# Will this change to a Trainium2 kernel pass its check?

The kernel runs 3 model parts in a row (electra, cnx2, lstm) on the 8 cores of one Trainium2 chip. It is written with Tile and Bass and kept as a source tree under src/, which a build step joins into one file. The check builds it, runs it in the instruction-level simulator with the race detector on, and compares the outputs with a reference. The source before the change passes.

## The change

~~~diff
--- a/src/common/lines.py
+++ b/src/common/lines.py
@@ -1,13 +1,15 @@
 from contextlib import contextmanager
+from src.common.waits import Waits
 class Line:
     def __init__(self, tc, name, step=1, fresh=False):
         self.sem, self.step, self.n, self.name = tc.alloc_semaphore(name, fresh=fresh), step, 0, name
+        self.wait = Waits(self.sem)
     def __call__(self, inst):
         inst.then_inc(self.sem, self.step)
         self.n += self.step
         return self.n
     def hold(self, engine, mark):
-        engine.wait_ge(self.sem, mark)
+        self.wait(engine, mark)
 class Section:
     def __init__(self, env, done):
         self.env, self.done_at, self.board, self.credit, self.settled = env, done, {}, {}, set()
--- a/src/common/stream.py
+++ b/src/common/stream.py
@@ -1,3 +1,4 @@
+from src.common.waits import Waits
 RING = 16
 LOADED = 16
 class Load:
@@ -5,7 +6,7 @@
         self.name, self.dst, self.src = name, dst, src
 class Stream:
     def __init__(self, env):
-        self.env, self.at, self.own, self.here = env, 0, 0, {}
+        self.env, self.at, self.own, self.here, self.waits = env, 0, 0, {}, {}
         self.ring = [env.tc.alloc_semaphore(f"load{i}") for i in range(RING)]
     def issue(self, s, loads, gate=None):
         eng = self.env.nc.sync
@@ -15,7 +16,7 @@
             slot, turn = self.at % RING, self.at // RING
             self.at += 1
             if turn:
-                eng.wait_ge(self.ring[slot], LOADED * turn)
+                self.wait(eng, self.ring[slot], LOADED * turn)
             self.start(s, eng, load, self.ring[slot], LOADED * (turn + 1))
     def issue_groups(self, s, eng, *groups):
         for group in groups:
@@ -23,6 +24,8 @@
             sem = self.env.tc.alloc_semaphore(f"own{self.own}")
             for load in group:
                 self.start(s, eng, load, sem, LOADED * len(group))
+    def wait(self, engine, sem, count):
+        self.waits.setdefault(sem.num, Waits(sem))(engine, count)
     def start(self, s, eng, load, sem, count):
         eng.dma_start(out=load.dst, in_=load.src).then_inc(sem, LOADED)
         self.here.setdefault(load.name, []).append((sem, count))
@@ -37,5 +40,5 @@
         for name in names:
             last = {sem.num: (sem, count) for sem, count in self.here[name][:first]}
             for sem, count in last.values():
-                engine.wait_ge(sem, count)
+                self.wait(engine, sem, count)
 
--- /dev/null
+++ b/src/common/waits.py
@@ -0,0 +1,8 @@
+class Waits:
+    def __init__(self, sem):
+        self.sem, self.passed = sem, {}
+    def __call__(self, engine, count):
+        if self.passed.get(engine.engine, 0) < count:
+            self.passed[engine.engine] = count
+            engine.wait_ge(self.sem, count)
+
--- a/src/lstm/layer.py
+++ b/src/lstm/layer.py
@@ -12,7 +12,7 @@
 FILL = {
     0: "rows 0, spin 6", 1: "rows 1, columns, spin 6", 2: "rows 2, bias, gain 0 6, spin 2", 3: "sums 0 6, gain 6 12, spin 2", 4: "0.project, spin 2, 0.flip",
     5: "sums 6 12, spin 2", 6: "0.up 0 12", 7: "0.turn, spin 1, 0.down 0 1", 8: "0.down 2, 1.project", 9: "1.flip, spin 5", 10: "0.total, spin 3",
-    11: "1.up 0 6, 2.project 0",
+    11: "1.up 0 6, 2.project 0, spin 4",
 }
 LEE = {1: "y0", 2: "y0", 3: "y0", 4: "y0", 5: "0.share_x", 9: "0.share_parts", 10: "1.share_x", 11: "0.share_out"}
 TAIL = """2.project 1, 1.up 6 9, 2.flip, 2.share_x, sqrt, 1.up 9 12, spin 3, 1.turn, 1.down 0, 2.up 0 6, 1.down 1, 2.up 6 12, 1.down 2, 1.share_parts,
--- a/src/lstm/post.py
+++ b/src/lstm/post.py
@@ -166,7 +166,7 @@
                 mm = nc.tensor.matmul(ps, lhsT=a["l_hid"][:, i, m, 0:r], rhs=a["l_wmdown"][:, m, 512 * n:512 * n + 512], start=m == 0, stop=m == 2)
             m = s.pe(mm)
             out = a["l_psend"][0:r, i, 512 * n:512 * n + 512]
-            if n == 1:
+            if n:
                 s.pe.hold(nc.scalar, m)
                 mark = (s.act, s.act(nc.scalar.activation(out, ps, Act.Copy)))
             else:
~~~

## Review

The diff makes Line.hold in src/common/lines.py skip a wait when the same engine has already passed an equal or higher count on the semaphore. This read starts from that hunk: who calls Line and hold, and does anything clear, reset or reuse a semaphore whose passed counts stay in the Waits record?

~~~text
$ cat -n src/common/lines.py | sed -n '1,75p'
1	from contextlib import contextmanager
2	class Line:
3	    def __init__(self, tc, name, step=1, fresh=False):
4	        self.sem, self.step, self.n, self.name = tc.alloc_semaphore(name, fresh=fresh), step, 0, name
5	    def __call__(self, inst):
6	        inst.then_inc(self.sem, self.step)
7	        self.n += self.step
8	        return self.n
9	    def hold(self, engine, mark):
10	        engine.wait_ge(self.sem, mark)
11	class Section:
12	    def __init__(self, env, done):
13	        self.env, self.done_at, self.board, self.credit, self.settled = env, done, {}, {}, set()
14	        self.pe, self.act, self.dve, self.pool = env.lines
15	    def done(self, line, mark, *names):
16	        whole = [self.env.arena[n][:] if isinstance(n, str) else self.env.arena.pair_of(n) for n in names]
17	        self.done_at.setdefault((line.sem, mark), []).extend(whole)
18	    def settle(self, engine, *keep):
19	        last, kept = {}, {line.sem.num for line in (*self.env.lines, *keep)}
20	        for line in self.env.transfers:
21	            if line.n and line.sem.num not in kept:
22	                last[line.sem.num] = (line.sem, line.n)
23	                self.settled.add(line.sem.num)
24	        for sem, mark in self.env.stream.ends():
25	            last[sem.num] = (sem, mark)
26	        for sem, mark in last.values():
27	            engine.wait_ge(sem, mark)
28	        dropped = [self.done_at.pop(key) for key in list(self.done_at) if key[0].num in last]
29	        listed = {t.tensor.name for tensors in self.done_at.values() for t in tensors}
30	        bare = {t.tensor.name: t for tensors in dropped for t in tensors if t.tensor.name not in listed}
31	        self.done_at.setdefault((self.pe.sem, self.pe.n), []).extend(bare.values())
32	    def close_lines(self):
33	        for line in (*self.env.lines, *self.env.transfers):
34	            if line.n and line.sem.num not in self.settled:
35	                self.done_at.setdefault((line.sem, line.n), [])
36	    def note(self, name, *marks):
37	        self.board[name] = marks
38	    def need(self, engine, *names):
39	        for name in names:
40	            for line, mark in self.board[name]:
41	                line.hold(engine, mark)
42	    def meet(self, *engines):
43	        for engine in engines:
44	            for line in self.env.lines:
45	                line.hold(engine, line.n)
46	    def give(self, bank, line, mark):
47	        self.credit[bank] = (line, mark)
48	    def take(self, bank):
49	        if bank in self.credit:
50	            line, mark = self.credit.pop(bank)
51	            line.hold(self.env.nc.tensor, mark)
52	        return self.env.arena.banks[bank[0]][:, bank[1], :]
53	@contextmanager
54	def section(env, name):
55	    done = {}
56	    with env.tc.tile_critical(name=name, done=done):
57	        sec = Section(env, done)
58	        yield sec
59	        sec.close_lines()
~~~

Lines 9-10 and 18-52 of src/common/lines.py show hold reached from need, meet and take, while settle waits directly and outside the new record; no clear stands there. This grep asks which places in src/ create lines or sections, hold, clear or wait, so that every wait the new record can drop is listed.

~~~text
$ grep -rnE 'Line\(|alloc_semaphore|section\(|wait_ge|sem_clear|\.clear|reset|fresh|\.hold\(|free_sem|release|If\(|For|loop|Stream\(|wait\(' src
src/electra/layer.py:6:    env.stream.hold(env.nc.sync, "e_x", first=1)
src/electra/rows.py:14:    env.stream.hold(nc.tensor, "e_rows")
src/electra/rows.py:20:        s.pe.hold(nc.scalar, s.pe(mm))
src/electra/rows.py:30:        s.pe.hold(nc.vector, parts[h][1])
src/electra/rows.py:35:            dve.hold(nc.vector, m)
src/electra/rows.py:38:    dve.hold(nc.tensor, m)
src/electra/rows.py:41:    dve.hold(nc.vector, m)
src/electra/rows.py:50:    env.stream.hold(nc.tensor, "e_wo", "e_res")
src/electra/rows.py:65:    s.dve.hold(nc.gpsimd, marks[-1])
src/electra/rows.py:68:    pool.hold(nc.gpsimd, m)
src/electra/leave.py:12:        dve.hold(nc.tensor, marks[k])
src/electra/leave.py:16:            pe.hold(nc.scalar, m)
src/electra/leave.py:19:            pe.hold(nc.vector, m)
src/electra/leave.py:21:    act.hold(nc.vector, act.n)
src/electra/leave.py:22:    dve.hold(nc.vector, dve.n)
src/electra/ffn.py:18:        dve.hold(nc.tensor, marks[k])
src/electra/ffn.py:22:            pe.hold(nc.scalar, m)
src/electra/ffn.py:25:            pe.hold(nc.vector, m)
src/electra/ffn.py:31:        line.hold(nc.tensor, m)
src/electra/ffn.py:32:    env.stream.hold(nc.tensor, "e_brow")
src/electra/ffn.py:36:        env.stream.hold(nc.tensor, "e_wup", first=g + 1)
src/electra/ffn.py:43:        pe.hold(nc.scalar, mark)
src/electra/ffn.py:56:        env.stream.hold(nc.tensor, "e_wdown", first=half + 1)
src/electra/ffn.py:60:                s.act.hold(nc.tensor, hid[k // GROUP])
src/electra/ffn.py:65:    s.dve.hold(nc.gpsimd, marks[-1])
src/electra/ffn.py:67:    pool.hold(nc.gpsimd, m)
src/electra/attend.py:24:        pe.hold(nc.vector, scored[n])
src/electra/attend.py:27:        dve.hold(nc.scalar, peaked[n])
src/electra/attend.py:29:            pe.hold(nc.scalar, turned[n - 2])
src/electra/attend.py:36:        act.hold(nc.vector, expd[n])
src/electra/attend.py:37:        dve.hold(nc.vector, dve(nc.vector.reciprocal(total, total)))
src/electra/attend.py:42:        dve.hold(nc.tensor, normed[n])
src/electra/attend.py:46:        pe.hold(nc.scalar, turned[n])
src/electra/attend.py:48:            pe.hold(nc.scalar, mixed[n - 2])
src/electra/attend.py:54:        act.hold(nc.tensor, copied[n])
src/electra/attend.py:61:        pe.hold(nc.vector, mixed[n])
src/electra/attend.py:86:            dve.hold(nc.gpsimd, kept[2])
src/electra/attend.py:87:            pool.hold(nc.gpsimd, zeros)
src/electra/attend.py:89:    dve.hold(nc.gpsimd, kept[TILES - 1])
src/electra/qkv.py:20:            pe.hold(nc.vector, mark)
(156 lines in all)
~~~

The list was cut at 40 of 156 lines, all holds in src/electra, so it did not show the creators. This narrower grep asks where lines, semaphores, sections and streams are made and which direct waits, clears or branches stand in src/ outside hold.

~~~text
$ grep -rnE 'Line\(|alloc_semaphore|tile_critical|wait_ge|clear|fresh|Stream\(|tc\.(If|For|loop)|barrier|import.*(Line|Stream)|with section|\.passed|Waits' src
src/schedule.py:26:    with section(env, "main") as s:
src/common/lines.py:3:    def __init__(self, tc, name, step=1, fresh=False):
src/common/lines.py:4:        self.sem, self.step, self.n, self.name = tc.alloc_semaphore(name, fresh=fresh), step, 0, name
src/common/lines.py:10:        engine.wait_ge(self.sem, mark)
src/common/lines.py:27:            engine.wait_ge(sem, mark)
src/common/lines.py:56:    with env.tc.tile_critical(name=name, done=done):
src/common/stream.py:9:        self.ring = [env.tc.alloc_semaphore(f"load{i}") for i in range(RING)]
src/common/stream.py:18:                eng.wait_ge(self.ring[slot], LOADED * turn)
src/common/stream.py:23:            sem = self.env.tc.alloc_semaphore(f"own{self.own}")
src/common/stream.py:40:                engine.wait_ge(sem, count)
src/common/env.py:2:from src.common.lines import Line
src/common/env.py:3:from src.common.stream import Stream
src/common/env.py:9:        self.lines = [Line(tc, n) for n in ("pe", "act", "dve", "pool")]
src/common/env.py:11:        self.stream = Stream(self)
src/common/exchange.py:1:from src.common.lines import Line
src/common/exchange.py:6:        self.arrived = Line(env.tc, f"{name}_in", ARRIVED, fresh=True)
src/common/exchange.py:10:        self.sent = Line(env.tc, f"{self.name}_out{len(self.outs) or ''}", env.nc.gpsimd.remote_dma_broadcast_local_sem_inc)
~~~

The diff passes the fresh argument of alloc_semaphore on unchanged, and the new record trusts that counts never fall; this grep asks where the libraries define alloc_semaphore, tile_critical and the clearing of semaphores.

~~~text
$ grep -rnE 'def (alloc_semaphore|tile_critical|wait_ge|sem_clear|free_semaphore|.*critical.*)|fresh' lib/concourse
(library or docs, not printed)
~~~

src/schedule.py:26 is the one section, and the direct waits are in src/common/lines.py and src/common/stream.py; no clear appears in src/. The src grep also shows two Lines in src/common/exchange.py with remote counts. Who increments arrived and sent?

~~~text
$ cat -n src/common/exchange.py | sed -n '1,60p'
1	from src.common.lines import Line
2	ARRIVED = 16
3	class Mail:
4	    def __init__(self, env, name, renew=False):
5	        self.name, self.renew, self.outs = name, renew, []
6	        self.arrived = Line(env.tc, f"{name}_in", ARRIVED, fresh=True)
7	        env.transfers.append(self.arrived)
8	        self.own(env)
9	    def own(self, env):
10	        self.sent = Line(env.tc, f"{self.name}_out{len(self.outs) or ''}", env.nc.gpsimd.remote_dma_broadcast_local_sem_inc)
11	        self.outs.append(self.sent)
12	        env.transfers.append(self.sent)
13	    def send(self, env, dst, src, kind, pattern, **sizes):
14	        if self.renew and self.sent.n:
15	            self.own(env)
16	        env.nc.gpsimd.remote_dma_broadcast_einops(dst, src, self.arrived.sem, self.sent.sem, sizes=sizes or None, **{kind: pattern})
17	        self.arrived.n += ARRIVED
18	        self.sent.n += self.sent.step
19	        return self.arrived.n
20	    def close(self, s, dst, src):
21	        s.done(self.arrived, self.arrived.n, *dst)
22	        for sent in self.outs:
23	            s.done(sent, sent.n, *src)
24	def hello(env, s):
25	    a, mail = env.arena, Mail(env, "hello")
26	    s.need(env.nc.gpsimd, "half")
27	    mail.send(env, a["hello"][:].rearrange("p (r f) -> p r f", f=1), a["half"][0:1, 0:1], "repeat", "R p f -> S p R f")
28	    mail.close(s, ["hello"], ["half"])
~~~

The alloc grep pointed to lib/concourse/tile_rust.pyi:734-751 and 847-849; it said fresh takes an id outside a poison set. The post.py hunk changes the test n == 1 to n. What values does n take at lines 156-189 of src/lstm/post.py, and on which engines do those holds stand?

~~~text
$ cat -n src/lstm/post.py | sed -n '128,195p'
128	        self.need(nc.vector, "scale")
129	        s.need(nc.vector, "l_sums")
130	        self.before("turned", nc.vector, 2)
131	        z, mv = a["l_zf"][0:r, :], a["l_mv"][0:r, i, :]
132	        m2 = s.dve(nc.vector.scalar_tensor_tensor(out=z, in0=a["l_sums"][0:r, :], scalar=mv[:, 0:1], in1=ps, op0=Op.mult, op1=Op.add))
133	        s.give(self.banks["up"], s.dve, m2)
134	        s.dve.hold(nc.vector, m2)
135	        z = s.dve(nc.vector.tensor_scalar_mul(a["l_z"][0:r, i, :], z, mv[:, 2:3]))
136	        self.note("z", (s.dve, z))
137	        s.done(s.pe, m, "l_X", "l_wmup")
138	        s.done(s.dve, z, "l_z", "l_zf", "l_mv", "l_sums")
139	    def turn(self):
140	        a, nc, s, r, i = self.a, self.nc, self.s, self.r, self.ring
141	        ps = s.take(self.banks["turn"])[:, 0:3 * r].rearrange("p (m r) -> p m r", m=3)
142	        self.need(nc.tensor, "z")
143	        for m in range(3):
144	            mm = transpose(self.env, ps[:, m, :], a["l_z"][0:r, i, 128 * m:128 * m + 128], a["ident"][0:r, 0:r])
145	        mark = s.pe(mm)
146	        self.note("turned", (s.pe, mark))
147	        s.pe.hold(nc.scalar, mark)
148	        s.need(nc.scalar, "l_bmup")
149	        self.before("hid_read", nc.scalar, 2)
150	        for m in range(3):
151	            h = s.act(nc.scalar.activation(a["l_hid"][:, i, m, 0:r], ps[:, m, :], Act.Relu, bias=a["l_bmup"][:, m:m + 1]))
152	            self.note(f"hid{m}_", (s.act, h))
153	        s.give(self.banks["turn"], s.act, h)
154	        s.done(s.pe, mark, "l_z", "ident")
155	        s.done(s.act, h, "l_hid", "l_bmup")
156	    def down(self, *ns):
157	        a, nc, s, r, i = self.a, self.nc, self.s, self.r, self.ring
158	        self.env.stream.hold(nc.tensor, "l_wmdown")
159	        for e in (nc.scalar, nc.vector):
160	            self.before("p_sent", e, 2)
161	        for n in ns:
162	            bank = self.banks["down"][n]
163	            ps = s.take(bank)[0:r, :]
164	            for m in range(3):
165	                self.need(nc.tensor, f"hid{m}_")
166	                mm = nc.tensor.matmul(ps, lhsT=a["l_hid"][:, i, m, 0:r], rhs=a["l_wmdown"][:, m, 512 * n:512 * n + 512], start=m == 0, stop=m == 2)
167	            m = s.pe(mm)
168	            out = a["l_psend"][0:r, i, 512 * n:512 * n + 512]
169	            if n == 1:
170	                s.pe.hold(nc.scalar, m)
171	                mark = (s.act, s.act(nc.scalar.activation(out, ps, Act.Copy)))
172	            else:
173	                s.pe.hold(nc.vector, m)
174	                mark = (s.dve, s.dve(nc.vector.tensor_copy(out=out, in_=ps)))
175	            self.note(f"part{n}_", mark)
176	            s.give(bank, *mark)
177	        self.note("hid_read", (s.pe, m))
178	        s.done(s.pe, s.pe.n, "l_hid", "l_wmdown")
179	        s.done(s.act, s.act.n, "l_psend")
180	        s.done(s.dve, s.dve.n, "l_psend")
181	    def share_parts(self):
182	        r = self.r
183	        for n in range(3):
184	            self.need(self.nc.gpsimd, f"part{n}_")
185	        m = self.p_mail.send(self.env, self.a["l_precv"][0:r, self.g, :, :], self.a["l_psend"][0:r, self.ring, :], "rearrange", "R p (S f) -> S p R f")
186	        self.note("precv", (self.p_mail.arrived, m))
187	        self.s.done(self.p_mail.arrived, m, "l_precv")
188	        self.note("p_sent", (self.p_mail.sent, self.p_mail.sent.n))
189	        self.s.done(self.p_mail.sent, self.p_mail.sent.n, "l_psend")
190	    def total(self):
191	        a, nc, s, g, r = self.a, self.nc, self.s, self.g, self.r
192	        ps = s.take(self.banks["total"])[0:r, 0:UNITS]
193	        self.bias(ps, "l_bmd")
194	        self.need(nc.tensor, "precv")
195	        for k in range(8):
~~~

The earlier grep listed waits and sections, and left open where FILL is consumed. The diff adds spin 4 to FILL 11 in src/lstm/layer.py. What does spin emit, on which engine, with what tile and semaphore, and who reads LEE and TAIL?

~~~text
$ cat -n src/lstm/layer.py | sed -n '1,80p'
1	from concourse import mybir
2	from src.common import tables
3	from src.common.exchange import Mail
4	from src.common.pe import linger, spin
5	from src.electra import leave
6	from src.lstm import prepare, rows
7	from src.lstm.config import STEPS, TILES
8	from src.lstm.last import Last
9	from src.lstm.post import Post
10	from src.lstm.recur import Recurrence
11	Act = mybir.ActivationFunctionType
12	FILL = {
13	    0: "rows 0, spin 6", 1: "rows 1, columns, spin 6", 2: "rows 2, bias, gain 0 6, spin 2", 3: "sums 0 6, gain 6 12, spin 2", 4: "0.project, spin 2, 0.flip",
14	    5: "sums 6 12, spin 2", 6: "0.up 0 12", 7: "0.turn, spin 1, 0.down 0 1", 8: "0.down 2, 1.project", 9: "1.flip, spin 5", 10: "0.total, spin 3",
15	    11: "1.up 0 6, 2.project 0",
16	}
17	LEE = {1: "y0", 2: "y0", 3: "y0", 4: "y0", 5: "0.share_x", 9: "0.share_parts", 10: "1.share_x", 11: "0.share_out"}
18	TAIL = """2.project 1, 1.up 6 9, 2.flip, 2.share_x, sqrt, 1.up 9 12, spin 3, 1.turn, 1.down 0, 2.up 0 6, 1.down 1, 2.up 6 12, 1.down 2, 1.share_parts,
19	    2.finish, 1.total, 1.share_out, 2.total"""
20	RESIDUAL = {1: 0, 2: 1, 7: 2}
21	STORES = {6: "e_y0all", 7: "l_y1r"}
22	class Stages:
23	    def __init__(self, env, s, posts, y0):
24	        self.env, self.s, self.posts, self.share = env, s, posts, y0
25	    def __call__(self, names):
26	        for name, *args in (n.split() for n in names.split(",") if n.strip()):
27	            tile, _, what = name.rpartition(".")
28	            getattr(self.posts[int(tile)] if tile else self, what)(*map(int, args))
29	    def spin(self, n):
30	        spin(self.env, self.s, (1, 0), n)
31	    def rows(self, t):
32	        rows.turn(self.env, self.s, t)
33	    def columns(self):
34	        prepare.mlp_columns(self.env, self.s)
35	    def bias(self):
36	        prepare.mlp_bias(self.env, self.s)
37	    def gain(self, a, b):
38	        prepare.mlp_gain(self.env, self.s, range(a, b))
39	    def sums(self, a, b):
40	        prepare.mlp_sums(self.env, self.s, range(a, b), (2, 1))
41	    def sqrt(self):
42	        tables.warm(self.env, self.s, Act.Sqrt)
43	    def y0(self):
44	        self.share.quarter(self.s)
45	def run(env, s, behind_y1, loads):
46	    env.stream.issue(s, behind_y1, gate=s.board["y1_sent"][0])
47	    mails = {n: Mail(env, f"l_{n}") for n in ("x0", "x1", "p0", "p1", "p2", "o0", "o1", "o2")}
48	    posts = [(Last if g == 2 else Post)(env, s, g, steps, mails[f"x{g % 2}"], mails[f"p{g}"], mails[f"o{g}"]) for g, steps in enumerate(TILES)]
49	    rec, y0 = Recurrence(env, s), leave.Share(env)
50	    stages = Stages(env, s, posts, y0)
51	    tables.warm(env, s, Act.Sigmoid)
52	    rows.gather(env, s)
53	    for i in range(STEPS):
54	        step(env, s, rec, posts, i, stages)
55	        env.stream.issue(s, loads[i] if i < len(loads) else [], gate=(s.dve, rec.copied))
56	        if i in STORES:
57	            s.done(s.dve, rec.copied, STORES[i])
58	    rec.close()
59	    rec.mails[(STEPS - 1) % 2].arrived.hold(env.nc.tensor, rec.arrived[STEPS])
60	    stages(TAIL)
61	    s.settle(env.nc.scalar, *(p.o_mail.arrived for p in posts), y0.mail.arrived)
62	    return posts
63	def step(env, s, rec, posts, i, stages):
64	    nc = env.nc
65	    if i == 0:
66	        env.stream.hold(nc.tensor, "l_bin", "l_wback")
67	        s.need(nc.tensor, "l_start", "l_win")
68	        rec.bias(0)
69	        rec.gates_h(0, stop=False)
70	        s.need(nc.tensor, "y1t_first0")
71	        rec.gates_x(0, range(0, 3))
72	        s.need(nc.tensor, "y1t_first1")
73	        rec.ready = s.pe(rec.gates_x(0, range(3, 6), stop=True))
74	        s.need(nc.tensor, "y1t")
75	    else:
76	        rec.gates_h(i)
77	        for e in (nc.vector, nc.gpsimd):
78	            rec.mails[(i - 1) % 2].arrived.hold(e, rec.arrived[i])
79	        next(p for p in posts if i - 1 in p.steps).keep(i - 1)
80	        stages(LEE.get(i, ""))
~~~

src/lstm/layer.py:29-30 sends spin to bank (1, 0), and lines 15-19 leave 1.up and 2.project unfinished between step 11 and TAIL. down in post.py:161-176 moves n = 2 from vector to scalar. Does Post place up, project or another open sum in bank (1, 0)?

~~~text
$ cat -n src/lstm/post.py | sed -n '1,80p'
1	from concourse import bass, mybir
2	from concourse.alu_op_type import AluOpType as Op
3	from src.common import norm
4	from src.common.pe import transpose
5	from src.lstm.config import BATCH, EPS, MID, SLOTS, UNITS, weight_slot
6	Act = mybir.ActivationFunctionType
7	HALF = UNITS // 2
8	RINGS = {"project": (3, 1), "flip": (2, 0), "up": (3, 0), "turn": (2, 1), "down": ((3, 0), (2, 0), (2, 1)), "total": (3, 1)}
9	class Post:
10	    banks, root = RINGS, "pool"
11	    def __init__(self, env, s, g, steps, x_mail, p_mail, o_mail):
12	        self.env, self.s, self.g, self.a, self.nc, self.steps = env, s, g, env.arena, env.nc, steps
13	        self.r, self.ring = BATCH * len(steps), g % 2
14	        self.x_mail, self.p_mail, self.o_mail = x_mail, p_mail, o_mail
15	    def note(self, key, *marks):
16	        self.s.note(f"{key}{self.g}", *marks)
17	    def need(self, engine, *keys):
18	        self.s.need(engine, *(f"{key}{self.g}" for key in keys))
19	    def before(self, key, engine, n=1):
20	        if self.g >= n:
21	            self.s.need(engine, f"{key}{self.g - n}")
22	    def residual(self):
23	        a, g, r, row = self.a, self.g, self.r, BATCH * self.steps[0]
24	        rows = slice(row % 128, row % 128 + r)
25	        src = a["l_y1r"][rows, row // 128, bass.ds(self.env.pid["pool"] % 4 * UNITS, UNITS)]
26	        self.s.need(self.nc.gpsimd, f"l_y1r{row // 128}")
27	        self.before("xo_made", self.nc.gpsimd, 2)
28	        if rows.start:
29	            self.s.pool.hold(self.nc.gpsimd, self.s.pool.n)
30	        self.note("xres", (self.s.pool, self.s.pool(self.nc.gpsimd.tensor_copy(out=a["l_xres"][0:r, self.ring, :], in_=src))))
31	        if rows.start:
32	            self.s.pool.hold(self.nc.gpsimd, self.s.pool.n)
33	        self.s.done(self.s.pool, self.s.pool.n, "l_xres")
34	    def bias(self, ps, name, cols=slice(0, UNITS)):
35	        a = self.a
36	        self.env.stream.hold(self.nc.tensor, name)
37	        self.nc.tensor.matmul(ps, lhsT=a["ones"][0:1, 0:ps.shape[0]], rhs=a[name][:, cols], start=True, stop=False)
38	    def keep(self, step):
39	        a, s, k = self.a, self.s, BATCH * self.steps.index(step)
40	        if k == 0:
41	            self.before("kept_read", self.nc.vector)
42	        m = s.dve(self.nc.vector.tensor_copy(out=a["l_tr"][:, :, k:k + BATCH], in_=a["l_hT"][:, step + 1, :].rearrange("p (c b) -> p c b", b=BATCH)))
43	        self.note("kept", (s.dve, m))
44	        s.done(s.dve, m, "l_tr", "l_hT")
45	    def project(self, part=None):
46	        a, nc, s, g, r = self.a, self.nc, self.s, self.g, self.r
47	        bank, xo = self.banks["project"], a["l_xo"][0:r, g, :]
48	        ps = (a.banks[bank[0]][:, bank[1], :] if part else s.take(bank))[:, 0:UNITS]
49	        if part:
50	            out, h = ps[r - BATCH:r, :], lambda c: a["l_hT"][:, self.steps[-1] + 1, BATCH * c:BATCH * c + BATCH]
51	        else:
52	            n = r if part is None else r - BATCH
53	            out, h = ps[0:n, :], lambda c: a["l_tr"][:, c, 0:n]
54	            self.need(nc.tensor, "kept")
55	        self.env.stream.hold(nc.tensor, "l_wo")
56	        self.bias(out, "l_bo")
57	        for c in range(SLOTS):
58	            mm = nc.tensor.matmul(out, lhsT=h(c), rhs=a["l_wo"][:, weight_slot(c), :], start=False, stop=c == SLOTS - 1)
59	        m = s.pe(mm)
60	        self.note("kept_read", (s.pe, m))
61	        if part == 0:
62	            return
63	        s.pe.hold(nc.vector, m)
64	        self.need(nc.vector, "xres")
65	        self.before("flipped", nc.vector, 2)
66	        self.before("x_sent", nc.vector, 2)
67	        x = [s.dve(nc.vector.tensor_tensor(out=out, in0=ps[0:r, :], in1=a["l_xres"][0:r, self.ring, :], op=Op.add)) for out in (a["l_xs"][0:r, self.ring, :], xo)]
68	        s.give(bank, s.dve, x[1])
69	        self.note("xs", (s.dve, x[0]))
70	        self.note("xo_made", (s.dve, x[1]))
71	        s.dve.hold(nc.vector, x[1])
72	        st = s.dve(nc.vector.bn_stats(out=a["l_st"][0:r, self.ring, :], in_=xo))
73	        self.note("st", (s.dve, st))
74	        s.done(s.pe, m, "l_hT", "l_tr", "l_wo", "l_bo", "ones")
75	        s.done(s.dve, st, "l_xres", "l_xo", "l_st", "l_xs")
76	    def flip(self):
77	        a, nc, s, r = self.a, self.nc, self.s, self.r
78	        ps, xs = s.take(self.banks["flip"]), a["l_xs"][0:r, self.ring, :]
79	        self.need(nc.tensor, "xs")
80	        for h in range(2):
~~~

src/lstm/layer.py:4 imports spin from src/common/pe.py. For the added spin 4, the open question is what it writes and what it waits for; this grep asks for the body of that file.

~~~text
$ grep -rnE . src/common/pe.py
1:def spin(env, s, bank, n):
2:    a, ps = env.arena, s.take(bank)
3:    for _ in range(n):
4:        for j in range(4):
5:            env.nc.tensor.matmul(ps[32 * j:32 * j + 32, :], lhsT=a["ones"][:, 0:32], rhs=a["zeros"][:], start=True, stop=True)
6:def linger(env, s, bank, sent, n):
7:    sent[0].hold(env.nc.tensor, sent[1])
8:    spin(env, s, bank, n)
9:def transpose(env, out, src, ident):
10:    return env.nc.tensor.matmul(out, lhsT=src, rhs=ident, start=True, stop=True)
~~~

src/common/pe.py:1-5 shows spin overwrites its whole bank with start=True products and gives no mark; RINGS puts up in (3, 0) and project in (3, 1), but layer.py:48 builds tile 2 with Last. Following that name from layer.py:8: in which bank does 2.project 0 leave its sums?

~~~text
$ cat -n src/lstm/last.py | sed -n '1,75p'
1	from concourse import mybir
2	from concourse.alu_op_type import AluOpType as Op
3	from src.common.exchange import Mail
4	from src.common.pe import linger, transpose
5	from src.lstm.config import SLOTS, UNITS
6	from src.lstm.post import HALF, Post
7	Act = mybir.ActivationFunctionType
8	BLOCK = 64
9	class Last(Post):
10	    banks = {"project": (0, 0), "flip": (0, 1), "up": (0, 0), "turn": ((1, 1), (0, 1), (1, 1)), "down": ((3, 0), (2, 0), (2, 1)), "total": ((3, 1), (0, 0))}
11	    root = "act"
12	    def __init__(self, *args):
13	        super().__init__(*args)
14	        self.second = Mail(self.env, "l_x2")
15	    def share_x(self):
16	        a, env, r, i = self.a, self.env, self.r, self.ring
17	        x, xT = self.X(), a["l_xT"][:, i, :, :].rearrange("p h r -> p (h r)")
18	        half = lambda mail, h: mail.send(env, x[:, 6 * h:6 * h + 6, :], xT[:, r * h:r * h + r], "repeat", "R (k q) f -> S (q R) k f", k=6, q=16)
19	        self.need(self.nc.gpsimd, "xT", "st")
20	        half(self.x_mail, 0)
21	        m = self.x_mail.send(env, a["l_stall"][0:r, i, :, :], a["l_st"][0:r, i, :], "repeat", "R p f -> S p R f")
22	        self.note("x", (self.x_mail.arrived, m))
23	        self.note("x_sent", (self.x_mail.sent, self.x_mail.sent.n))
24	        self.note("xb", (self.second.arrived, half(self.second, 1)))
25	    def up(self, first, end):
26	        a, nc, s, bank, x = self.a, self.nc, self.s, self.banks["up"], self.X()
27	        if first == 0:
28	            self.scale()
29	            linger(self.env, s, (1, 0), s.board[f"x_sent{self.g}"][0], 2)
30	        else:
31	            self.need(nc.tensor, "xb")
32	        self.need(nc.tensor, "x")
33	        ps = (s.take(bank) if first == 0 else a.banks[bank[0]][:, bank[1], :])[0:self.r, 0:384]
34	        for k in range(first, end):
35	            mm = nc.tensor.matmul(ps, lhsT=x[:, k, :], rhs=a["l_wmup"][:, k, :], start=k == 0, stop=k == SLOTS - 1)
36	        if end == SLOTS:
37	            self.note("up", (s.pe, s.pe(mm)))
38	            s.done(s.pe, s.pe.n, "l_X", "l_wmup")
39	    def finish(self):
40	        a, nc, s, r, i = self.a, self.nc, self.s, self.r, self.ring
41	        ps, mv = a.banks[self.banks["up"][0]][0:r, self.banks["up"][1], :], a["l_mv"][0:r, i, :]
42	        cols = [slice(128 * m, 128 * m + 128) for m in range(3)]
43	        self.need(nc.vector, "up", "scale")
44	        self.before("turned", nc.vector, 2)
45	        self.before("hid_read", nc.scalar, 2)
46	        for e in (nc.scalar, nc.vector):
47	            self.before("p_sent", e, 2)
48	        s.need(nc.vector, "l_sums")
49	        z = []
50	        for c in cols:
51	            zf = s.dve(nc.vector.scalar_tensor_tensor(out=a["l_zf"][0:r, c], in0=a["l_sums"][0:r, c], scalar=mv[:, 0:1], in1=ps[:, c], op0=Op.mult, op1=Op.add))
52	            s.dve.hold(nc.vector, zf)
53	            z.append(s.dve(nc.vector.tensor_scalar_mul(a["l_z"][0:r, i, c], a["l_zf"][0:r, c], mv[:, 2:3])))
54	        s.give(self.banks["up"], s.dve, zf)
55	        hid = [self.hidden(m, cols[m], z[m]) for m in range(2)]
56	        self.env.stream.hold(nc.tensor, "l_wmdown")
57	        banks = [s.take(bank)[0:r, :] for bank in self.banks["down"]]
58	        for m in range(3):
59	            if m == 1:
60	                hid.append(self.hidden(2, cols[2], z[2]))
61	            s.act.hold(nc.tensor, hid[m])
62	            w = a["l_wmdown"][:, m, :].rearrange("p (s n f) -> p n s f", s=8, n=3)
63	            for n in range(3):
64	                mm = nc.tensor.matmul(banks[n].rearrange("p (s f) -> p s f", s=8), lhsT=a["l_hid"][:, i, m, 0:r], rhs=w[:, n], start=m == 0, stop=m == 2)
65	                if m == 2:
66	                    self.leave(n, banks[n], s.pe(mm))
67	        s.done(s.pe, s.pe.n, "l_hid", "l_wmdown", "l_z", "ident")
68	        s.done(s.act, s.act.n, "l_hid", "l_bmup", "l_psend")
69	        s.done(s.dve, s.dve.n, "l_z", "l_zf", "l_mv", "l_sums", "l_psend")
70	    def hidden(self, m, cols, z):
71	        a, nc, s, r, bank = self.a, self.nc, self.s, self.r, self.banks["turn"][m]
72	        ps = s.take(bank)[:, 0:r]
73	        s.dve.hold(nc.tensor, z)
74	        s.pe.hold(nc.scalar, s.pe(transpose(self.env, ps, a["l_z"][0:r, self.ring, cols], a["ident"][0:r, 0:r])))
75	        s.need(nc.scalar, "l_bmup")
~~~

src/lstm/last.py:10 puts 2.project in bank (0, 0) and post.py:8 puts 1.up in (3, 0), so neither open sum lies in spin's bank (1, 0). Which code in src/lstm otherwise places, takes or gives banks, in particular the recurrence, and where does step 11 run FILL?

~~~text
$ grep -rnE '\(1, ?[01]\)|banks\[1\]|banks = |take\(|give\(|FILL|^STEPS|^TILES|bank =|stages\(|rec\.' src/lstm
src/lstm/recur.py:23:        self.s.take((0, i % 2))
src/lstm/recur.py:44:        s.give((0, i % 2), s.act, self.out_gate)
src/lstm/recur.py:52:        oT, cT = s.take((1, 1)).bitcast(BF16)[0:V, 0:128], s.take((1, 0))[0:V, 0:128]
src/lstm/recur.py:61:        s.give((1, 0), s.act, t)
src/lstm/recur.py:65:        s.give((1, 1), s.dve, m)
src/lstm/config.py:1:STEPS, BATCH, H = 12, 32, 1536
src/lstm/config.py:6:TILES = (range(0, 4), range(4, 8), range(8, 12))
src/lstm/layer.py:12:FILL = {
src/lstm/layer.py:30:        spin(self.env, self.s, (1, 0), n)
src/lstm/layer.py:55:        env.stream.issue(s, loads[i] if i < len(loads) else [], gate=(s.dve, rec.copied))
src/lstm/layer.py:57:            s.done(s.dve, rec.copied, STORES[i])
src/lstm/layer.py:58:    rec.close()
src/lstm/layer.py:59:    rec.mails[(STEPS - 1) % 2].arrived.hold(env.nc.tensor, rec.arrived[STEPS])
src/lstm/layer.py:60:    stages(TAIL)
src/lstm/layer.py:68:        rec.bias(0)
src/lstm/layer.py:69:        rec.gates_h(0, stop=False)
src/lstm/layer.py:71:        rec.gates_x(0, range(0, 3))
src/lstm/layer.py:73:        rec.ready = s.pe(rec.gates_x(0, range(3, 6), stop=True))
src/lstm/layer.py:76:        rec.gates_h(i)
src/lstm/layer.py:78:            rec.mails[(i - 1) % 2].arrived.hold(e, rec.arrived[i])
src/lstm/layer.py:80:        stages(LEE.get(i, ""))
src/lstm/layer.py:81:    rec.cell(i)
src/lstm/layer.py:83:        rec.bias(i + 1)
src/lstm/layer.py:84:        rec.gates_x(i + 1)
src/lstm/layer.py:85:    rec.share(i)
src/lstm/layer.py:86:    stages(FILL[i])
src/lstm/layer.py:88:        linger(env, s, (1, 0), (rec.mails[i % 2].sent, rec.mails[i % 2].sent.n), 1)
src/lstm/last.py:10:    banks = {"project": (0, 0), "flip": (0, 1), "up": (0, 0), "turn": ((1, 1), (0, 1), (1, 1)), "down": ((3, 0), (2, 0), (2, 1)), "total": ((3, 1), (0, 0))}
src/lstm/last.py:29:            linger(self.env, s, (1, 0), s.board[f"x_sent{self.g}"][0], 2)
src/lstm/last.py:33:        ps = (s.take(bank) if first == 0 else a.banks[bank[0]][:, bank[1], :])[0:self.r, 0:384]
src/lstm/last.py:54:        s.give(self.banks["up"], s.dve, zf)
src/lstm/last.py:57:        banks = [s.take(bank)[0:r, :] for bank in self.banks["down"]]
src/lstm/last.py:71:        a, nc, s, r, bank = self.a, self.nc, self.s, self.r, self.banks["turn"][m]
src/lstm/last.py:72:        ps = s.take(bank)[:, 0:r]
src/lstm/last.py:77:        s.give(bank, s.act, h)
src/lstm/last.py:88:        s.give(self.banks["down"][n], line, m)
src/lstm/last.py:94:        linger(self.env, s, (1, 0), (self.p_mail.sent, self.p_mail.sent.n), 1)
src/lstm/last.py:99:            ps = s.take(bank)[0:r, 0:HALF]
src/lstm/rows.py:25:        ps = s.take((2, h))
src/lstm/rows.py:30:        s.give((2, h), s.act, c)
(60 lines in all)
~~~

The list puts the gates in (0, i % 2), and recur.py:52-65 takes (1, 0) and gives it at mark t, before the FILL of layer.py:86. This read, following those lines, asks whether t covers every reader of (1, 0), and how the recurrence counts its arrivals against holds that may now be dropped.

~~~text
$ cat -n src/lstm/recur.py | sed -n '8,85p'
8	class Recurrence:
9	    def __init__(self, env, s):
10	        self.env, self.s, self.mails = env, s, [Mail(env, f"l_h{i}", renew=True) for i in range(2)]
11	        self.arrived = {}
12	    def bank(self, i):
13	        return self.env.arena.banks[0][:, i % 2, 0:G]
14	    def gates(self, i, lhs, w, slots, start=False, stop=False):
15	        ps = self.bank(i)
16	        for c in slots:
17	            for j in range(CT):
18	                mm = self.env.nc.tensor.matmul(ps[BATCH * j:BATCH * j + BATCH, :].rearrange("p (g v) -> p g v", g=4), lhsT=lhs(c),
19	                                               rhs=w(c)[:, :, V * j:V * j + V], start=start and c == 0, stop=stop and c == slots[-1])
20	        return mm
21	    def bias(self, i):
22	        a = self.env.arena
23	        self.s.take((0, i % 2))
24	        return self.gates(i, lambda c: a["ones"][0:1, 0:BATCH], lambda c: a["l_bin"][:], [0], start=True)
25	    def gates_x(self, i, slots=range(XK), stop=False):
26	        a = self.env.arena
27	        return self.gates(i, lambda c: a["y1t"][:, c, BATCH * i:BATCH * i + BATCH], lambda c: a["l_win"][:, c, :, :], slots, stop=stop)
28	    def gates_h(self, i, stop=True):
29	        a, nc = self.env.arena, self.env.nc
30	        if i in self.arrived:
31	            self.mails[(i - 1) % 2].arrived.hold(nc.tensor, self.arrived[i])
32	        mm = self.gates(i, lambda c: a["l_hT"][:, i, BATCH * c:BATCH * c + BATCH], lambda c: a["l_wback"][:, weight_slot(c), :, :], range(SLOTS), stop=stop)
33	        self.ready = self.s.pe(mm) if stop else None
34	    def cell(self, i):
35	        s, nc, a = self.s, self.env.nc, self.env.arena
36	        ps, gc, m2 = self.bank(i), a["l_gc"], a["l_m"]
37	        iff = a["l_if"][:, i % 2, :]
38	        s.pe.hold(nc.scalar, self.ready)
39	        s.act(nc.scalar.activation(gc[:, 0:V], ps[:, 2 * V:3 * V], Act.Tanh))
40	        m = s.act(nc.scalar.activation(iff, ps[:, 0:2 * V], Act.Sigmoid))
41	        s.act.hold(nc.vector, m)
42	        self.terms = s.dve(nc.vector.tensor_tensor(out=a["l_t"][:], in0=iff, in1=gc[:], op=Op.mult))
43	        self.out_gate = s.act(nc.scalar.activation(a["l_o"][:], ps[:, 3 * V:4 * V], Act.Sigmoid))
44	        s.give((0, i % 2), s.act, self.out_gate)
45	        mail = self.mails[i % 2]
46	        mail.sent.hold(nc.vector, mail.sent.n)
47	        if i + 1 < STEPS:
48	            s.dve.hold(nc.vector, s.dve(nc.vector.tensor_tensor(out=m2[:], in0=iff, in1=gc[:], op=Op.mult)))
49	            s.dve(nc.vector.tensor_tensor(out=gc[:, V:2 * V], in0=m2[:, 0:V], in1=m2[:, V:2 * V], op=Op.add))
50	    def share(self, i):
51	        env, s, nc, a = self.env, self.s, self.env.nc, self.env.arena
52	        oT, cT = s.take((1, 1)).bitcast(BF16)[0:V, 0:128], s.take((1, 0))[0:V, 0:128]
53	        hs, mail, ident = a["l_hs"][:, i % 2, :], self.mails[i % 2], a["ident"]
54	        s.dve.hold(nc.tensor, self.terms)
55	        nc.tensor.matmul(cT, lhsT=a["l_t"][:, 0:V], rhs=ident[:], start=True, stop=False)
56	        m = s.pe(nc.tensor.matmul(cT, lhsT=a["l_t"][:, V:2 * V], rhs=ident[:], start=False, stop=True))
57	        s.act.hold(nc.tensor, self.out_gate)
58	        turned = s.pe(nc.tensor.transpose(oT, a["l_o"][:], ident[:]))
59	        s.pe.hold(nc.scalar, m)
60	        t = s.act(nc.scalar.activation(a["l_tc"][:], cT, Act.Tanh))
61	        s.give((1, 0), s.act, t)
62	        s.pe.hold(nc.vector, turned)
63	        s.act.hold(nc.vector, t)
64	        m = s.dve(nc.vector.tensor_tensor(out=hs, in0=oT, in1=a["l_tc"][:], op=Op.mult))
65	        s.give((1, 1), s.dve, m)
66	        s.dve.hold(nc.gpsimd, m)
67	        self.copied = m
68	        dst = a["l_hT"][:, i + 1, :].rearrange("p (k f) -> p k f", k=3)
69	        self.arrived[i + 1] = mail.send(env, dst, hs, "repeat", "R (k q) f -> S (q R) k f", k=3, q=16)
70	    def close(self):
71	        s = self.s
72	        s.done(s.pe, s.pe.n, "l_hT", "l_wback", "l_win", "y1t", "l_bin", "ones", "l_t", "l_o")
73	        s.done(s.act, s.act.n, "l_if", "l_o", "l_gc", "l_tc")
74	        s.done(s.dve, s.dve.n, "l_if", "l_o", "l_gc", "l_m", "l_tc", "l_t", "l_hs")
75	        for mail in self.mails:
76	            mail.close(s, ["l_hT"], ["l_hs"])
~~~

recur.py:51-61 closes the bank question: PE fills (1, 0), scalar reads it at line 60, and line 61 gives it at that mark. Arrivals keep one rising count and a renewed send makes a new Line. Still open: the library's ordering and hashing of engine names, and the rest of the readers in last.py and layer.py:81-90. Does the changed kernel pass the check?

## Verdict

1. The change drops a wait when the same engine already waited for at least that count on the same semaphore, adds spin 4 at step 11, and moves down n = 2 from vector to scalar.
2. Dropped waits: lines.py:6-8 and exchange.py:17-18 only raise counts; the src grep shows no clear and one section, schedule.py:26. Renewed sends get a new Line (exchange.py:14-15) and so a new record. An in-order engine therefore stays behind its earlier wait. settle (lines.py:27) waits directly.
3. Added spin: pe.py:2 takes (1, 0); recur.py:60-61 gives it at the mark of its scalar reader, so PE waits for that. The open sums lie elsewhere: 1.up in (3, 0), post.py:8; 2.project in (0, 0), last.py:10. Step 11's gates are in (0, 1), recur.py:13.
4. down n = 2: scalar holds PE's mark (post.py:170), the p_sent lines (159-160) ask for nothing at tiles 0 and 1 (post.py:20), the tiles whose down stage FILL and TAIL run, part2 carries the act mark to share_parts (183-184), the bank is given at that mark (176), and done covers l_psend on act (179). Scalar waits for a product issued before it, so no cycle shows.
5. Open: vector loses the PE wait of n = 2, and another access could have leaned on it; not every vector write was read. Library handling of engine keys was not read. Both weigh little; the step 2 risk weighs most and comes out safe.

Forecast: passes.

## The check

~~~text
tile_stack_electra_cnx2_lstm.py: 43 modules, 1871 lines
Relative error of output 0 in the simulator: 4.166e-03
Relative error of output 1 in the simulator: 5.172e-03
Relative error of output 2 in the simulator: 6.189e-03
1 passed
~~~

## What the pass rests on

The changed kernel passed; the output does not show which of the open points mattered. Its safety rests most on src/common/waits.py keeping the highest passed count for each engine apart. Does the kernel fail when one engine's wait also counts as passed for the others, and which error does the check give?

Waits in src/common/waits.py keys passed by engine.engine, so each engine has its own record. With one key for every engine, the first hold on a count silences the same or a lower count on the others. src/lstm/layer.py:77-78 holds vector and gpsimd on the same arrival count that recur.py:31 already held on tensor, so both holds vanish, and vector can read l_hT (post.py:42) before the remote data has arrived. Unordered accesses of this kind should fail as a data race.

~~~diff
--- a/src/common/waits.py
+++ b/src/common/waits.py
@@ -2,7 +2,7 @@
     def __init__(self, sem):
         self.sem, self.passed = sem, {}
     def __call__(self, engine, count):
-        if self.passed.get(engine.engine, 0) < count:
-            self.passed[engine.engine] = count
+        if self.passed.get(0, 0) < count:
+            self.passed[0] = count
             engine.wait_ge(self.sem, count)
 
~~~

The build should go through and the run on 8 cores should fail with a data race reported by the race detector, likely at an early access whose second engine lost its hold, perhaps before the LSTM.

~~~text
tile_stack_electra_cnx2_lstm.py: 43 modules, 1871 lines
E   concourse.bass_interp.WorkerRaceCondition: Worker process crashed during simulation: 1 (exit code 1), 2 (exit code 1), 3 (exit code 1), 4 (exit code 1), 5 (exit code 1), 6 (exit code 1), 7 (exit code 1), 8 (exit code 1)
E   Worker 1 raised bass_rust.RaceCondition: Single-core race (core 0)
E   READ(timed_kernel/e_x_177) without proper synchronization with prior op WRITE(timed_kernel/e_x_177) that updates load0 to 16, but this READ only waited on load0 >= 0. The prior op is SDMA packets on HWDGE queue of SP (qSPDynamicHW) engines 0,1,2,3,4,5,6,7,8,9,10,11,12,13,14,15 (#0 on engine 0).
E   Prior Instruction I-236 :  SP DMACopy out=[dt.bfloat16@timed_kernel/e_x_177_set:[[2560, 128], [512, 2], [1, 512]]] in=[dt.bfloat16@electra_x_set:[[512, 128], [65536, 2], [1, 512]]] queue=qSPDynamicHW mode=Copy oob_is_err=True cce_op=AluOpType.bypass single_packet=False ant_dge_precooked=True  update:S[load0]+=16 layer=timed_kernel
E   Current Instruction I-296 :  PE Matmult wait:S[Pool_88]>=2 out=[dt.float32@pair0_set:[[1024, 128], [1, 128]]] in=[dt.bfloat16@timed_kernel/ident_96_set:[[128, 128], [1, 128]], dt.bfloat16@timed_kernel/e_x_177_set:[[2560, 128], [1, 128]]] start_tensor_calc=True stop_tensor_calc=True tile_size=(128, 128) tile_position=(0, 0)  layer=timed_kernel
E   Prior WRITE AP: PhysicalAccessPattern(ap=[[2560, 128], [512, 2], [1, 512]], offset=0, dtype=dt.bfloat16, dynamic_ap_info=None, memref='timed_kernel/e_x_177', memsetref='timed_kernel/e_x_177_set', shape_register=None, bass_ap=None)
E   Current READ AP: PhysicalAccessPattern(ap=[[2560, 128], [1, 128]], offset=0, dtype=dt.bfloat16, dynamic_ap_info=None, memref='timed_kernel/e_x_177', memsetref='timed_kernel/e_x_177_set', shape_register=None, bass_ap=None)
E   Shadow view of prior WRITE:10
E   Shadow view of current READ:27
E   Prior Instruction Traceback:
E     File "test_sim_stack_electra_cnx2_lstm.py", line 1161, in test_tile_stack_electra_cnx2_lstm
E       _rtest()
E     File "test_sim_stack_electra_cnx2_lstm.py", line 867, in test_tile_stack_electra_cnx2_lstm
E       _ret = tile_stack_electra_cnx2_lstm_kernel(tc, ins, outs)
E     File "src/main.py:13, in tile_stack_electra_cnx2_lstm_kernel
E       schedule__run(common_env__Env(tc, ins, outs))
E     File "src/schedule.py:27, in schedule__run
E       schedule__start(env, s)
E     File "src/schedule.py:16, in schedule__start
E       env.stream.issue(s, x)
E     File "src/common/stream.py:20, in issue
E       self.start(s, eng, load, self.ring[slot], common_stream__LOADED * (turn + 1))
E     File "src/common/stream.py:30, in start
E       eng.dma_start(out=load.dst, in_=load.src).then_inc(sem, common_stream__LOADED)
E   Current Instruction Traceback:
E     File "test_sim_stack_electra_cnx2_lstm.py", line 1161, in test_tile_stack_electra_cnx2_lstm
E       _rtest()
E     File "test_sim_stack_electra_cnx2_lstm.py", line 867, in test_tile_stack_electra_cnx2_lstm
E       _ret = tile_stack_electra_cnx2_lstm_kernel(tc, ins, outs)
E     File "src/main.py:13, in tile_stack_electra_cnx2_lstm_kernel
E       schedule__run(common_env__Env(tc, ins, outs))
E     File "src/schedule.py:32, in schedule__run
E       electra_layer__run(env, s, cnx2_loads__small(env, 0) + w_in[0:1],
E     File "src/electra/layer.py:8, in electra_layer__run
E       electra_qkv__run(env, s)
E     File "src/electra/qkv.py:43, in electra_qkv__run
E       turn(t)
E     File "src/electra/qkv.py:16, in turn
E       mm = common_pe__transpose(env, ps[:, 128 * k:128 * k + 128], a["e_x"][:, t, 128 * k:128 * k + 128], ident[:])
E     File "src/common/pe.py:10, in common_pe__transpose
E       return env.nc.tensor.matmul(out, lhsT=src, rhs=ident, start=True, stop=True)
E   caused by RuntimeError: in instruction I-296: OpDebugInfo(OpDebugInfoData { op_name: None, tensorizer_id: None, filename: Some("tile_stack_electra_cnx2_lstm.py"), lineno: Some(353), bass_funcname: Some("common_pe__transpose"), kernel_name: Some("test_tile_stack_electra_cnx2_lstm:timed_kernel"), 
E   (The other workers' errors are in this exception's `raised`, and on stderr.)
1 failed
~~~

## Why

Waits in src/common/waits.py drops a wait where the same engine has already waited for at least that count on that semaphore, so the engine's later instructions still follow its earlier wait. The changed kernel passed. With one record per semaphore shared by all engines, the run ended in WorkerRaceCondition: on core 0 a PE Matmult read e_x, written by the DMA that raises load0 to 16, having waited only for load0 >= 0. The sync hold at src/electra/layer.py:6 likely silenced PE's; the run does not isolate that, nor do the runs isolate the added spin 4 or down n = 2 on scalar. In these runs, PE's read of e_x held where no other engine's wait could replace PE's own, and raced where one could.

Read before the verdict: src/common/lines.py:1-75, src/common/exchange.py:1-60, src/lstm/post.py:128-195, src/lstm/layer.py:1-80, src/lstm/post.py:1-80, src/lstm/last.py:1-75, src/lstm/recur.py:8-85.
